# Will this change to a Trainium2 kernel pass its check?

The kernel runs 3 model parts in a row (nemotron, olmoe, olmo) on the 8 cores of one Trainium2 chip. It is written with Tile and Bass and kept as a source tree under src/, which a build step joins into one file. The check builds it, runs it in the instruction-level simulator with the race detector on, and compares the outputs with a reference. The source before the change passes.

## The change

~~~diff
--- a/src/common/stream.py
+++ b/src/common/stream.py
@@ -9,6 +9,7 @@
     into: object = None
     piece: int | None = None
 SHORT = 2048
+PORTION = 2048
 class Loads(list):
     def take(self, area, name, src, piece=None):
         tile = area.tile([*src.shape], BF16, name)
@@ -18,6 +19,13 @@
         return self.take(area, name, weights.rearrange("(p k) c -> p k c", k=n), piece)
 def short(loads):
     return [one._replace(piece=SHORT) for one in loads]
+def portions(load, limit):
+    into, src = load.tile[:] if load.into is None else load.into, load.src
+    row = 2
+    for n in into.shape[2:]:
+        row *= n
+    step = max(1, limit // row)
+    return [(into[:, k : k + step], src[:, k : k + step]) for k in range(0, into.shape[1], step)]
 class Stream:
     def __init__(self, tc):
         self.tc, self.issued = tc, 0
@@ -26,8 +34,8 @@
     def aside(self, loads):
         for one in loads:
             self.tc.nc.scalar.dma_start(out=one.tile[:] if one.into is None else one.into, in_=one.src)
-    def issue(self, name, loads, after=()):
-        sync, done, count = self.tc.nc.sync, {}, Counter()
+    def issue(self, name, loads, after=(), ahead=None):
+        sync, done, count, under_way = self.tc.nc.sync, {}, Counter(), []
         with self.tc.tile_critical(name=f"load_{name}", done=done) as section:
             for entry in loads:
                 together = entry if isinstance(entry, list) else [entry]
@@ -36,10 +44,18 @@
                 if count[lane]:
                     sync.wait_ge(lane, count[lane])
                 for one in together:
+                    if ahead and len(together) == 1:
+                        for into, src in portions(one, PORTION):
+                            if len(under_way) >= ahead:
+                                sync.wait_ge(*under_way.pop(0))
+                            sync.dma_start(out=into, in_=src).then_inc(lane, 16)
+                            count[lane] += 16
+                            under_way.append((lane, count[lane]))
+                        continue
                     into = one.tile[:] if one.into is None else one.into
                     cut = {} if one.piece is None else {"max_dma_last_dim": one.piece}
                     sync.dma_start(out=into, in_=one.src, **cut).then_inc(lane, 16)
-                count[lane] += 16 * len(together)
+                    count[lane] += 16
                 landed = {one.tile[:].tensor.name: one.tile for one in together}
                 done[lane, count[lane]] = self.latest[lane] = [*landed.values()]
         wait_for(self.tc, section, after, "DMA engines reserved for the exchange")
--- a/src/nemotron/schedule.py
+++ b/src/nemotron/schedule.py
@@ -30,7 +30,7 @@
         attention.attention(L)
 def project_and_share(L):
     second_head = L.exchange.sends_into(L.heads[1].mix.every)
-    L.stream.issue("nemotron_second", weights.up_proj(L, (0, 6, 8), (1, 0, 2), (1, 2, 4)), after=second_head)
+    L.stream.issue("nemotron_second", weights.up_proj(L, (0, 6, 8), (1, 0, 1)), after=second_head)
     norm2.gains2(L)
     oproj.project_out(L)
     area = L.area("x2")
@@ -38,7 +38,7 @@
     L.part = Box("part", [2, 2, T], BF16, L.mid, L.mid, stacked=True)
     with L.exchange.block(NO + 1, [box.every for box in (*L.x2, L.part)], barrier="x2"):
         last = oproj.send_x2(L)
-    cuts = [(1, 4, 6), (1, 6, 8)] + [(2, r, r + 2) for r in range(0, CORES, 2)]
+    cuts = [(1, 1, 2)] + [(1, r, r + 2) for r in range(2, CORES, 2)] + [(2, r, r + 2) for r in range(0, CORES, 2)]
     L.stream.issue("nemotron_third", weights.up_proj(L, *cuts) + weights.down_proj(L), after=[last])
 def up_projection(L):
     L.keep_warm("up")
--- a/src/olmoe/config.py
+++ b/src/olmoe/config.py
@@ -18,7 +18,7 @@
 SCORE_SCALE = 0.088388348
 NEG = -1.0e30
 BARRIER = "olmoe"
-WARM = {"x": 6, "gain": 1, "rms": 6, "q": 6, "sums": 8, "rows": 16, "x2": 40, "up": 8, "hidden": 46}
+WARM = {"x": 6, "gain": 1, "rms": 6, "q": 0, "sums": 8, "rows": 16, "x2": 40, "up": 8, "hidden": 46}
 SHARDS = {name: BY_COLUMN for name in ("w_q", "w_k", "w_v")} | {
     "w_o": BY_ROW, "g_qn": BY_ENTRY, "g_kn": BY_ENTRY, "w_gate": BY_MATRIX, "w_up": BY_MATRIX,
     "w_down": ("core_a", None, ("core_b", "hbm")),
--- a/src/olmoe/schedule.py
+++ b/src/olmoe/schedule.py
@@ -16,7 +16,7 @@
     L.stream.issue("olmoe_q_k", [weights.row_loads(L)] + short(L.attention_loads[:2]))
 def second_loads(L, x):
     L.gate_up = {}
-    L.stream.issue("olmoe_first", L.attention_loads[2:] + weights.gate_up_loads(L, 0), after=x.sent)
+    L.stream.issue("olmoe_first", L.attention_loads[2:] + weights.gate_up_loads(L, 0), after=x.sent, ahead=3)
 def attend(L, x):
     L.sums = Box("sums", [2, T], F32, L.attention, L.inbox, stacked=True)
     L.x2 = L.inbox.tile([T, D], BF16, "x2")
@@ -44,14 +44,14 @@
         L.keep_warm("sums")
         attention.norm_factors(L)
         attention.attend(L)
-        L.stream.issue("olmoe_gate", weights.gate_up_loads(L, 1, ("w_gate",)))
+        L.stream.issue("olmoe_gate", weights.gate_up_loads(L, 1, ("w_gate",)), ahead=3)
         outproj.send_partial_rows(L)
         constants.spread_gates(L)
         constants.spread_expert_gain(L)
         routing.assign_slots(L)
         routing.slots_on_partitions(L)
         overflow.count_tokens(L)
-        L.stream.issue("olmoe_up", weights.gate_up_loads(L, 1, ("w_up",)))
+        L.stream.issue("olmoe_up", weights.gate_up_loads(L, 1, ("w_up",)), ahead=3)
         L.keep_warm("rows")
         outproj.send_residual_rows(L, x)
         L.keep_warm("x2")
@@ -67,7 +67,7 @@
     experts.gather_tokens(L)
     experts.token_rms(L)
     experts.gate_up_half(L, 0, wait=lambda: None)
-    L.stream.issue("olmoe_down", weights.down_loads(L))
+    L.stream.issue("olmoe_down", weights.down_loads(L), ahead=3)
     routing.slot_scales(L)
     experts.gate_up_half(L, 1, wait=lambda: L.keep_warm("up"))
     experts.hidden_rows(L)
~~~

## Review

The diff's largest hunk rewrites Stream.issue in src/common/stream.py. How does the source before the change choose a lane, place its waits, and hand the done counts to tile_critical?

~~~text
$ cat -n src/common/stream.py | sed -n '1,60p'
1	from collections import Counter
2	from typing import NamedTuple
3	from src.common.base import BF16
4	from src.common.order import wait_for
5	LANES = 10
6	class Load(NamedTuple):
7	    tile: object
8	    src: object
9	    into: object = None
10	    piece: int | None = None
11	SHORT = 2048
12	class Loads(list):
13	    def take(self, area, name, src, piece=None):
14	        tile = area.tile([*src.shape], BF16, name)
15	        self.append(Load(tile, src, piece=piece))
16	        return tile
17	    def matrix(self, area, name, weights, n, piece=None):
18	        return self.take(area, name, weights.rearrange("(p k) c -> p k c", k=n), piece)
19	def short(loads):
20	    return [one._replace(piece=SHORT) for one in loads]
21	class Stream:
22	    def __init__(self, tc):
23	        self.tc, self.issued = tc, 0
24	        self.lanes = [tc.alloc_semaphore(f"lane{k}") for k in range(LANES)]
25	        self.latest = {}
26	    def aside(self, loads):
27	        for one in loads:
28	            self.tc.nc.scalar.dma_start(out=one.tile[:] if one.into is None else one.into, in_=one.src)
29	    def issue(self, name, loads, after=()):
30	        sync, done, count = self.tc.nc.sync, {}, Counter()
31	        with self.tc.tile_critical(name=f"load_{name}", done=done) as section:
32	            for entry in loads:
33	                together = entry if isinstance(entry, list) else [entry]
34	                lane = self.lanes[self.issued % LANES]
35	                self.issued += 1
36	                if count[lane]:
37	                    sync.wait_ge(lane, count[lane])
38	                for one in together:
39	                    into = one.tile[:] if one.into is None else one.into
40	                    cut = {} if one.piece is None else {"max_dma_last_dim": one.piece}
41	                    sync.dma_start(out=into, in_=one.src, **cut).then_inc(lane, 16)
42	                count[lane] += 16 * len(together)
43	                landed = {one.tile[:].tensor.name: one.tile for one in together}
44	                done[lane, count[lane]] = self.latest[lane] = [*landed.values()]
45	        wait_for(self.tc, section, after, "DMA engines reserved for the exchange")
~~~

Lines 34-44 of src/common/stream.py show one lane per entry, a wait at 37 before a lane is reused in the same section, and done keyed by the lane's running count after the entry; where self.latest is read was not shown. Under the diff, portions of one entry share a lane, and the new wait names a partial count while up to two later portions may be in flight. What do the docs say of semaphore order and DMA increments?

~~~text
$ grep -rnE '[Ss]emaphore.*(race|ambig|order)|race.*[Ss]emaphore|same (queue|ring).*(order|FIFO|complete)|(complete|finish).*(in order|out of order)|FIFO' docs
(library or docs, not printed)
~~~

The search pointed to docs/trainium-docs/engines/05-dma-engines.md, line 131 on ordering of a hardware queue and line 147 on engines that finish independently, each adding one to the count. From the diff's partial waits: what do these lines say of two transfers in flight on one semaphore, and of a wait at a count below their sum?

~~~text
$ cat -n docs/trainium-docs/engines/05-dma-engines.md | sed -n '128,188p'
(library or docs, not printed)
~~~

Lines 147-152 answer that engines finish independently and that, of two transfers in flight on one semaphore, the later can fill the earlier one's count, so a partial wait is ambiguous. That hazard could arise where one olmoe entry is cut in several portions. From gate_up_loads and down_loads in the diff: where are they?

~~~text
$ grep -rnE 'gate_up_loads|down_loads|attention_loads|\.latest|stream\.issue|def up_proj|def down_proj' src
src/nemotron/schedule.py:16:    L.stream.issue("nemotron_first", [*loads, weights.second_norm(L)])
src/nemotron/schedule.py:33:    L.stream.issue("nemotron_second", weights.up_proj(L, (0, 6, 8), (1, 0, 2), (1, 2, 4)), after=second_head)
src/nemotron/schedule.py:42:    L.stream.issue("nemotron_third", weights.up_proj(L, *cuts) + weights.down_proj(L), after=[last])
src/nemotron/schedule.py:43:def up_projection(L):
src/nemotron/schedule.py:55:def down_projection(L, x):
src/nemotron/weights.py:11:    L.stream.issue("nemotron_x", [Load(tile, x[b], into=tile[0:TH]) for b, tile in enumerate(L.x)])
src/nemotron/weights.py:41:def up_proj(L, *cuts):
src/nemotron/weights.py:47:def down_proj(L):
src/common/stream.py:25:        self.latest = {}
src/common/stream.py:44:                done[lane, count[lane]] = self.latest[lane] = [*landed.values()]
src/olmoe/schedule.py:15:    L.attention_loads = weights.attention_loads(L)
src/olmoe/schedule.py:16:    L.stream.issue("olmoe_q_k", [weights.row_loads(L)] + short(L.attention_loads[:2]))
src/olmoe/schedule.py:19:    L.stream.issue("olmoe_first", L.attention_loads[2:] + weights.gate_up_loads(L, 0), after=x.sent)
src/olmoe/schedule.py:47:        L.stream.issue("olmoe_gate", weights.gate_up_loads(L, 1, ("w_gate",)))
src/olmoe/schedule.py:54:        L.stream.issue("olmoe_up", weights.gate_up_loads(L, 1, ("w_up",)))
src/olmoe/schedule.py:70:    L.stream.issue("olmoe_down", weights.down_loads(L))
src/olmoe/weights.py:19:def attention_loads(L):
src/olmoe/weights.py:24:def gate_up_loads(L, c, names=("w_gate", "w_up")):
src/olmoe/weights.py:33:def down_loads(L):
src/olmo/schedule.py:38:    L.stream.issue("olmo_q", [weights.row_loads(L)] + short(L.qkv_loads[:1]))
src/olmo/schedule.py:41:    L.stream.issue("olmo_early_keys", loads, after=halves.sent)
src/olmo/schedule.py:44:    L.stream.issue("olmo_cache", loads)
src/olmo/schedule.py:67:    L.stream.issue("olmo_gate_up", weights.w_o_gate_up_loads(L))
src/olmo/schedule.py:74:    L.stream.issue("olmo_down", weights.down_loads(L))
src/olmo/weights.py:26:def w_o_gate_up_loads(L):
src/olmo/weights.py:36:def down_loads(L):
src/olmo/out.py:26:    landed = [*sum(L.stream.latest.values(), []), L.row_b, L.row_g, *[box.every for box in boxes], L.z_all, L.d_all]
~~~

The documentation lines state the hardware side; what the check's simulator reports for a wait that several increments can reach was not shown there. From the diff's wait_ge on a lane with later portions in flight: which library lines name a semaphore race?

~~~text
$ grep -rnE '[Ss]emaphore race|sem(aphore)?_race|SemaphoreRace|detect_race|race_detect' lib/concourse
(library or docs, not printed)
~~~

The src listing answers that src/olmoe/weights.py defines attention_loads at 19, gate_up_loads at 24 and down_loads at 33, and src/olmo/out.py:26 reads latest; the library listing pointed to lib/concourse/race_detector.pyi:42, SemaphoreRace. Shapes and entries were not shown. What dimensions and grouping do the olmoe functions produce?

~~~text
$ cat -n src/olmoe/weights.py | sed -n '1,50p'
1	from src.common.base import BF16
2	from src.common.rows import ROWS
3	from src.common.stream import Load, Loads
4	from src.olmoe.config import DC, HL, KT, X, XC, XT
5	def row_loads(L):
6	    ins, area = L.ins, L.area("rows")
7	    L.rows = {}
8	    def rows16(name, shape, src):
9	        L.rows[name] = area.tile([ROWS, *shape], BF16, f"rows_{name}")
10	        return Load(L.rows[name], src)
11	    by_eight = "(a j) f -> a (j f)"
12	    loads = [rows16("g_a", [128], ins["g_a"].rearrange("(a f) -> a f", a=ROWS))]
13	    loads += [rows16(name, [8 * 64], ins[name].rearrange(by_eight, a=ROWS)) for name in ("cos", "sin")]
14	    L.gqk_row = area.tile([1, 2, DC], BF16, "gqk_row")
15	    loads += [Load(L.gqk_row, ins[g][:].unsqueeze(0), into=L.gqk_row[:, i]) for i, g in enumerate(("g_qn", "g_kn"))]
16	    loads.append(rows16("gates", [8 * X], ins["gates"].rearrange(by_eight, a=ROWS)))
17	    loads.append(rows16("g_m", [2, 64], ins["g_m"].rearrange("(c a f) -> a c f", c=2, a=ROWS)))
18	    return loads
19	def attention_loads(L):
20	    area, loads = L.area("qkvo"), Loads()
21	    L.w_q, L.w_k, L.w_v = (loads.matrix(area, name, L.ins[name], KT) for name in ("w_q", "w_k", "w_v"))
22	    L.w_o = loads.take(area, "w_o", L.ins["w_o"].rearrange("(h p) c -> p h c", h=HL))
23	    return loads
24	def gate_up_loads(L, c, names=("w_gate", "w_up")):
25	    if "w_gate" in names:
26	        L.gate_up_area = L.area("second" if c else "first")
27	    loads = Loads()
28	    for n in names:
29	        source = L.ins[n].rearrange("x (c p j) f -> x c p j f", c=2, j=8)
30	        for e in range(XC):
31	            L.gate_up[n, e, c] = loads.take(L.gate_up_area, f"{n}{e}_{c}", source[e, c])
32	    return loads
33	def down_loads(L):
34	    area, loads, L.w_down = L.area("down"), Loads(), {}
35	    for x in range(XT):
36	        src = L.ins["w_down"][x].rearrange("(p k) d -> p k d", k=4)
37	        n = 4 if x < XT - 1 else 2
38	        for i in range(0, 4, n):
39	            tile = loads.take(area, f"w_down{x}_{i}", src[:, i : i + n])
40	            L.w_down |= {(x, i + j): tile[:, j] for j in range(n)}
41	    return loads
~~~

Lines 19-41 of src/olmoe/weights.py answer that each load is a single three-dimensional entry, with eight rows for gate and up tiles and two or four for w_down, so several portions can share a lane; how many depends on the row widths, which were not shown. From SemaphoreRace at race_detector.pyi:42: do the lines around it state under which condition the check raises it?

~~~text
$ cat -n lib/concourse/race_detector.pyi | sed -n '1,80p'
(library or docs, not printed)
~~~

The stub lines name the class SemaphoreRace and its parent, and did not show the condition that raises it. From the same class name, in the documentation: which lines state the rule for waits below the total of increments in flight?

~~~text
$ grep -rnE 'SemaphoreRace|semaphore race|in flight (on|share)|share one semaphore|different (DMAs|increments)|ambiguous' docs
(library or docs, not printed)
~~~

This search of the documentation printed no line beyond 05-dma-engines.md:152 that states the rule, and the semaphore hazard still needs the real portion counts. From DC and KT in src/olmoe/weights.py and the WARM hunk of the diff: how are the sizes given, and where is keep_warm?

~~~text
$ grep -rnE '\b(DC|KT|XC|XT|HL|DI|TH|NO|CORES)\b.* = |def keep_warm|WARM|\.warm\b|keep_warm\("q"|w_gate"|w_v"' src
src/nemotron/config.py:7:KT = D // 128
src/nemotron/config.py:8:NO = 3
src/nemotron/config.py:13:TH = 96
src/nemotron/config.py:17:XC = KT // XB
src/nemotron/config.py:27:WARM = {"x": 80, "c": 6, "halves": 5, "heads": 4, "last_head": 10, "w_o": 26, "up": 44}
src/nemotron/config.py:28:SHARDS = {name: BY_COLUMN for name in ("w_q", "w_k", "w_v", "w_o", "w_up")} | {"w_down": BY_ROW}
src/nemotron/plan.py:3:from src.nemotron.config import WARM
src/nemotron/plan.py:39:    idle_matmuls, idle_columns = WARM, 128
src/nemotron/weights.py:31:    w_k, w_q, w_v = (by_partition(L.ins[name]) for name in ("w_k", "w_q", "w_v"))
src/common/base.py:8:CORES = 8
src/common/layer.py:12:        self.warm = Warm(tc.nc, self.constants)
src/common/layer.py:21:        self.stream, self.exchange, self.warm = program.stream, program.exchange, program.warm
src/common/layer.py:35:    def keep_warm(self, name, behind=None):
src/common/layer.py:40:            self.warm(self.idle_matmuls[name], ps, self.idle_columns, behind)
src/olmoe/experts.py:37:    for n, (ps, w) in enumerate(((L.ps_g, "w_gate"), (L.ps_u, "w_up"))):
src/olmoe/config.py:4:DC = D // CORES
src/olmoe/config.py:6:HL = 2
src/olmoe/config.py:9:XC = X // CORES
src/olmoe/config.py:11:XT = XC * TEAM
src/olmoe/config.py:16:KT = D // 128
src/olmoe/config.py:21:WARM = {"x": 6, "gain": 1, "rms": 6, "q": 6, "sums": 8, "rows": 16, "x2": 40, "up": 8, "hidden": 46}
src/olmoe/config.py:22:SHARDS = {name: BY_COLUMN for name in ("w_q", "w_k", "w_v")} | {
src/olmoe/config.py:23:    "w_o": BY_ROW, "g_qn": BY_ENTRY, "g_kn": BY_ENTRY, "w_gate": BY_MATRIX, "w_up": BY_MATRIX,
src/olmoe/overflow.py:60:        for n in ("w_gate", "w_up"):
src/olmoe/schedule.py:34:        L.keep_warm("q")
src/olmoe/schedule.py:47:        L.stream.issue("olmoe_gate", weights.gate_up_loads(L, 1, ("w_gate",)))
src/olmoe/plan.py:3:from src.olmoe.config import WARM
src/olmoe/plan.py:35:    idle_matmuls = WARM
src/olmoe/weights.py:21:    L.w_q, L.w_k, L.w_v = (loads.matrix(area, name, L.ins[name], KT) for name in ("w_q", "w_k", "w_v"))
src/olmoe/weights.py:24:def gate_up_loads(L, c, names=("w_gate", "w_up")):
src/olmoe/weights.py:25:    if "w_gate" in names:
src/olmo/config.py:4:DC = D // 128
src/olmo/config.py:5:HL = 2
src/olmo/config.py:28:WARM = {"keys": 5, "a": 28, "b": 27, "z": 12, "y": 3}
src/olmo/config.py:29:SHARDS = {name: BY_COLUMN for name in ("w_q", "w_k", "w_v", "w_o", "w_gate", "w_up")}
src/olmo/plan.py:3:from src.olmo.config import WARM
src/olmo/plan.py:30:    idle, idle_matmuls = "flips", WARM
src/olmo/weights.py:19:    L.w_q, L.w_k, L.w_v = (loads.matrix(area, name, L.ins[name], DC) for name in ("w_q", "w_k", "w_v"))
src/olmo/weights.py:31:        for name, chunks, area in (("w_gate", L.w_gate, gates), ("w_up", L.w_up, ups if k < 2 else late_ups)):
~~~

The listing places keep_warm at src/common/layer.py:35 and its call for q at src/olmoe/schedule.py:34; it gives DC and XC over CORES and KT as D over 128, with D and X not shown. From line 35: with zero idle matmuls, does keep_warm still open a PSUM tile?

~~~text
$ cat -n src/common/layer.py | sed -n '8,50p'
8	        self.tc, self.nc, self.arena = tc, tc.nc, arena
9	        self.ins, self.outs = ins, outs
10	        self.stream, self.exchange = Stream(tc), Exchange(tc)
11	        self.constants = Constants(tc.nc, arena.area("constants"))
12	        self.warm = Warm(tc.nc, self.constants)
13	class Layer:
14	    name = None
15	    areas = ()
16	    rings = ()
17	    idle = "idle"
18	    idle_matmuls, idle_columns = {}, 512
19	    def __init__(self, program, out):
20	        self.tc, self.nc, self.arena = program.tc, program.nc, program.arena
21	        self.stream, self.exchange, self.warm = program.stream, program.exchange, program.warm
22	        self.constants = program.constants
23	        self.ident, self.ident_f, self.ones, self.ones_f = self.constants.squares
24	        prefix = self.name + "_"
25	        self.ins = {k.removeprefix(prefix): v for k, v in program.ins.items() if k.startswith(prefix)}
26	        self.out = out
27	        for span in self.areas:
28	            setattr(self, span, self.area(span))
29	        for ring in self.rings:
30	            setattr(self, ring, self.arena.ring(f"{self.name}.{ring}"))
31	    def area(self, span):
32	        return self.arena.area(f"{self.name}.{span}")
33	    def bank(self, name, k=None, dtype=F32, shape=None):
34	        return self.arena.bank(f"{self.name}.{name}", k, dtype, shape)
35	    def keep_warm(self, name, behind=None):
36	        own = f"idle_{name}"
37	        at = own if f"{self.name}.{own}" in self.arena.plan.banks else self.idle
38	        if self.idle_matmuls[name]:
39	            ps = getattr(self, at).tile([128, 512], F32, "warm") if at in self.rings else self.bank(at)
40	            self.warm(self.idle_matmuls[name], ps, self.idle_columns, behind)
41	def input_shards(**layers):
42	    return {f"{layer}_{name}": axes for layer, shards in layers.items() for name, axes in shards.items()}
~~~

Line 38 of src/common/layer.py answers that a zero count opens no PSUM tile and calls no matmul, which closes the direct part of the WARM change. From up_proj and down_proj in the nemotron hunks: do the new cuts still load each row block?

~~~text
$ cat -n src/nemotron/weights.py | sed -n '24,62p'
24	    nc.scalar.preload_act_table_set(LN_EXP)
25	def second_norm(L):
26	    L.gb2_rows = rows = L.mid.tile([KT, 2, 128], BF16, "gb2_rows")
27	    source = {name: L.ins[name][:].rearrange("(k p) -> k p", p=128) for name in ("g_m", "b_m")}
28	    return [Load(rows, source[name], into=rows[:, i, :]) for i, name in enumerate(("g_m", "b_m"))]
29	def k_q_v(L):
30	    kv, q, loads = L.area("kv"), L.area("q"), Loads()
31	    w_k, w_q, w_v = (by_partition(L.ins[name]) for name in ("w_k", "w_q", "w_v"))
32	    cuts = [divmod(4 * k, XC) for k in range(KT // 4)]
33	    L.w_k = [loads.take(kv, f"w_k{b}", w_k[:, b]) for b in range(XB)]
34	    L.w_q = [loads.take(q, f"w_q{k}", w_q[:, b, c : c + 4]) for k, (b, c) in enumerate(cuts)]
35	    L.w_v = [loads.take(kv, f"w_v{b}", w_v[:, b]) for b in range(XB)]
36	    return loads
37	def out_proj(L):
38	    area, w_o, loads = L.area("o"), L.ins["w_o"].rearrange("(r h p) f -> h p r f", r=CORES, h=HEADS), Loads()
39	    L.w_o = [loads.take(area, f"w_o{h}", w_o[h]) for h in range(HEADS)]
40	    return loads
41	def up_proj(L, *cuts):
42	    w_up, loads = L.ins["w_up"].rearrange("(r n p) f -> n p r f", r=CORES, n=NO), Loads()
43	    for n, lo, hi in cuts:
44	        tile = loads.take(L.up, f"w_up{n}_{lo}", w_up[n][:, lo:hi])
45	        L.w_up |= {(n, r): tile[:, r - lo] for r in range(lo, hi)}
46	    return loads
47	def down_proj(L):
48	    area, w_down, loads = L.area("down"), L.ins["w_down"].rearrange("(i p) f -> p i f", p=128), Loads()
49	    L.w_down = []
50	    for g, cuts in enumerate(DOWN_CUTS):
51	        columns = w_down[:, :, g * 1024 : (g + 1) * 1024]
52	        L.w_down.append([loads.take(area, f"w_down{g}_{lo}", columns[:, lo:hi]) for lo, hi in zip(cuts, cuts[1:])])
53	    return loads
~~~

Lines 41-46 of src/nemotron/weights.py with the cuts in the diff show that the second cuts load rows (0, 6-8) and (1, 0-1), and the third cuts rows (1, 1-2) through (1, 6-8), so no row block is lost; readers of those tiles and their placement stay unread. From DC and KT: which sizes decide whether a w_v entry is cut in more than one portion?

~~~text
$ cat -n src/olmoe/config.py | sed -n '1,26p'
1	from src.common.base import BY_COLUMN, BY_ENTRY, BY_MATRIX, BY_ROW, CORES
2	T = 128
3	D = 2048
4	DC = D // CORES
5	TR = T // CORES
6	HL = 2
7	HD = 128
8	X = 32
9	XC = X // CORES
10	TEAM = 4
11	XT = XC * TEAM
12	DT = D // TEAM
13	HALF = DT // 2
14	F = 512
15	CAP = 32
16	KT = D // 128
17	EPS = 1e-05
18	SCORE_SCALE = 0.088388348
19	NEG = -1.0e30
20	BARRIER = "olmoe"
21	WARM = {"x": 6, "gain": 1, "rms": 6, "q": 6, "sums": 8, "rows": 16, "x2": 40, "up": 8, "hidden": 46}
22	SHARDS = {name: BY_COLUMN for name in ("w_q", "w_k", "w_v")} | {
23	    "w_o": BY_ROW, "g_qn": BY_ENTRY, "g_kn": BY_ENTRY, "w_gate": BY_MATRIX, "w_up": BY_MATRIX,
24	    "w_down": ("core_a", None, ("core_b", "hbm")),
25	}
~~~

src/olmoe/config.py gives D 2048 and KT 16, and DC = 2048 / 8 = 256. With DC the likely column count of a w_v shard, one row is 2 * 256 = 512 bytes, the step is 2048 / 512 = 4, and 16 / 4 = 4 portions share a lane. Open: the condition for SemaphoreRace, and the placement and readers of nemotron's w_up tiles. Does the check report the partial wait?

## Verdict

1. The change cuts olmoe entries into portions on one lane, at most three under way, and waits for the oldest portion's count. It also regroups nemotron's w_up loads and sets WARM q to 0.
2. Before, each entry went on one lane: stream.py:36-37 waited for the lane's whole count before more increments in that section, and line 44 published the lane's running count after the entry. No wait_ge in Stream.issue named a count that later transfers in flight could fill.
3. Now w_v likely has 4 portions (KT 16, DC 256, 512 bytes a row, step 4) at lane counts 16, 32, 48 and 64. Before the fourth, sync waits for 16 while the second and third may be in flight on that lane. 05-dma-engines.md:147-152 says that engines finish independently and a later transfer's increments can fill such a count. This weighs most: the wait can be met by different increments. The published total of 64 remains sound.
4. WARM q of 0: layer.py:38 skips the PSUM tile and the matmuls. Closed for keep_warm itself; the effect on timing was not examined.
5. nemotron w_up: weights.py:41-46 with the new cuts covers rows 0-8 of n = 1 once. Coverage is closed; placement and readers were not read, so this is open, of low weight.
6. The condition that raises SemaphoreRace was not read and stays open. The likely outcome is a report on a lane of olmoe_first.

Forecast: semaphore race.

## The check

~~~text
tile_stack_nemotron_olmoe_olmo_b.py: 50 modules, 2653 lines
E   concourse.bass_interp.WorkerRaceCondition: Worker process crashed during simulation: 1 (exit code 1), 2 (exit code 1), 3 (exit code 1), 4 (exit code 1), 5 (exit code 1), 6 (exit code 1), 7 (exit code 1), 8 (exit code 1)
E   Worker 1 raised bass_rust.SemaphoreRace: SP (I-3063) waits for semaphore $103 lane2 >= 80, which can be met by SP (I-3059) (incremented it to 80) and also by SP (I-3061) (incremented it to 112): on hardware the wait may pass after either.
E   (The other workers' errors are in this exception's `raised`, and on stderr.)
1 failed
~~~

## Finding the cause

The run answers that the partial wait is reported: SP (I-3063) waits for lane2 >= 80, met by I-3059 (to 80) and I-3061 (to 112). A cure would spread portions over lanes, so a tile would lie under several done keys. From done in the diff's tile_critical call: where does the library define it?

~~~text
$ grep -rnE 'def tile_critical|done=|done: |\bdone\[|in done\b|done\.items' lib/concourse/tile.py
(nothing)
~~~

The search in lib/concourse/tile.py printed no line, so the definition stands elsewhere or in a stub. From the same tile_critical call of the diff: in which library file is the section with its done argument described?

~~~text
$ grep -rnE 'tile_critical\(|\bdone\b.*(tile|sem|count|section)' lib/concourse
(library or docs, not printed)
~~~

The listing answers that lib/concourse/tile_rust.pyi:849 declares tile_critical. From there: may several done keys name one tile?

~~~text
$ cat -n lib/concourse/tile_rust.pyi | sed -n '849,928p'
(library or docs, not printed)
~~~

Line 854 gives done as a mapping from a semaphore and a count to a list of access patterns; whether one tile may stand under several keys was not shown. From that parameter name: which documentation lines explain done, its counts and keys?

~~~text
$ grep -rnE 'done=|`done`|done semaphore|`done\[' docs
(library or docs, not printed)
~~~

The search pointed to docs/trainium-docs/programming-models/02-tile.md, and its line 147 answers that a tile listed under more than one key counts as done with once every one of those values has been reached, and that values are measured from the section's entry. From lines 140-160 there: may sections share a lane?

~~~text
$ cat -n docs/trainium-docs/programming-models/02-tile.md | sed -n '134,166p'
(library or docs, not printed)
~~~

Lines 147 and 157 of 02-tile.md answer that a tile may stand under several keys, that values are measured from the section's entry, and that different sections may use one listed semaphore, so lanes may be shared between sections. Line 166 opens the kernel's own duties. Which of those would bind portions spread over several lanes?

~~~text
$ cat -n docs/trainium-docs/programming-models/02-tile.md | sed -n '166,190p'
(library or docs, not printed)
~~~

The earlier listing showed src/olmo/out.py:26 joining the values of stream.latest over all lanes. From that line: what is the list used for?

~~~text
$ cat -n src/olmo/out.py | sed -n '14,50p'
14	    parts = L.more_work.tile([B, 2], F32, "ss_parts")
15	    for n in range(2):
16	        nc.vector.tensor_reduce(parts[:, n : n + 1], half[n], AX.XY, ALU.add)
17	    for n in range(2):
18	        nc.vector.tensor_tensor(L.ss_m[64 * n : 64 * n + B], parts[:, 0:1], parts[:, 1:2], ALU.add)
19	    inverse_sqrt(nc, L.ss_m[:], L.ss_m[:], L.eps, 1.0 / D)
20	    nc.vector.scalar_tensor_tensor(L.res[:ROWS2], bf16_rows(L.d_all), L.ss_m[:], L.x1n[:ROWS2], ALU.mult, ALU.add)
21	    for n, queue in enumerate((nc.sync, nc.scalar)):
22	        rows = L.res[64 * n : 64 * n + B].rearrange("b r n -> b (r n)")
23	        queue.dma_start(out=L.out[:, 1024 * n : 1024 * (n + 1)], in_=rows)
24	def settle_all(L):
25	    boxes = (L.ss, L.a, L.b)
26	    landed = [*sum(L.stream.latest.values(), []), L.row_b, L.row_g, *[box.every for box in boxes], L.z_all, L.d_all]
27	    settle_program(L.tc, landed, [*[box.mine for box in boxes], L.z_mine, L.d_mine, L.v_new])
~~~

Lines 26-27 of src/olmo/out.py answer that latest is flattened into landed and handed to settle_program; how a repeated tile is treated was not shown, while lines 168-169 of 02-tile.md ask the kernel to list true values and to put its own waits or drains between instructions of the body. From settle_program: what does it do with each tile of that list?

~~~text
$ grep -rnE 'settle_program|landed|\.issued|\.lanes|def wait_for|clobber_nop|keepalive_nop' src
src/common/stream.py:31:        self.tc, self.issued = tc, 0
src/common/stream.py:32:        self.lanes = [tc.alloc_semaphore(f"lane{k}") for k in range(LANES)]
src/common/stream.py:42:                lane = self.lanes[self.issued % LANES]
src/common/stream.py:43:                self.issued += 1
src/common/stream.py:59:                landed = {one.tile[:].tensor.name: one.tile for one in together}
src/common/stream.py:60:                done[lane, count[lane]] = self.latest[lane] = [*landed.values()]
src/common/order.py:2:def wait_for(tc, inst, others, reason):
src/common/order.py:13:def settle_program(tc, landed, sent):
src/common/order.py:15:    sp.keepalive_nop([sp.lower_ap(t[:]) for t in landed])
src/common/order.py:16:    sp.clobber_nop([sp.lower_ap(t[:]) for t in sent])
src/olmo/out.py:4:from src.common.order import settle_program
src/olmo/out.py:26:    landed = [*sum(L.stream.latest.values(), []), L.row_b, L.row_g, *[box.every for box in boxes], L.z_all, L.d_all]
src/olmo/out.py:27:    settle_program(L.tc, landed, [*[box.mine for box in boxes], L.z_mine, L.d_mine, L.v_new])
~~~

The grep answers that settle_program at src/common/order.py:13-16 reads each landed tile in a keepalive_nop; no line printed shows special treatment of a repeated tile, so that is likely harmless. By 02-tile.md:147 and 157 several keys per tile and shared lanes are allowed. Does giving each portion its own turn of the ten lanes remove the ambiguous wait?

SP (I-3063) waits for lane2 >= 80, which I-3059 (to 80) and I-3061 (to 112) can both meet. In Stream.issue the change sends all portions of one entry on one lane, and with ahead=3 it appends (lane, count) for each and waits for the oldest while later portions on that lane are in flight: sync.wait_ge(*under_way.pop(0)). The engines of a transfer finish independently (05-dma-engines.md:147-152), so the increments of two transfers in flight on one lane can mix. The wait before a lane's reuse, formerly stream.py:36-37, stands once per entry and not per portion. The patch moves to the next lane for each further portion, waits for that lane's earlier count in the section if there is one, and publishes the entry's tile under each lane, which 02-tile.md:147 defines as finished when all are reached.

~~~diff
--- a/src/common/stream.py
+++ b/src/common/stream.py
@@ -45,7 +45,13 @@
                     sync.wait_ge(lane, count[lane])
                 for one in together:
                     if ahead and len(together) == 1:
-                        for into, src in portions(one, PORTION):
+                        for k, (into, src) in enumerate(portions(one, PORTION)):
+                            if k:
+                                done[lane, count[lane]] = self.latest[lane] = [one.tile]
+                                lane = self.lanes[self.issued % LANES]
+                                self.issued += 1
+                                if count[lane]:
+                                    sync.wait_ge(lane, count[lane])
                             if len(under_way) >= ahead:
                                 sync.wait_ge(*under_way.pop(0))
                             sync.dma_start(out=into, in_=src).then_inc(lane, 16)
~~~

The semaphore race on lane2 should go away, since at most three portions are under way on ten lanes and each lane is waited for before reuse. The check likely passes; the remaining doubt is the shifted lane order across sections and the nemotron w_up regrouping.

~~~text
tile_stack_nemotron_olmoe_olmo_b.py: 50 modules, 2659 lines
Relative error of output 0 in the simulator: 6.282e-03
Relative error of output 1 in the simulator: 7.243e-03
Relative error of output 2 in the simulator: 8.839e-03
1 passed
~~~

## Why

With `ahead=3`, the change in `Stream.issue` of src/common/stream.py put all portions of an entry on one lane semaphore, so `sync` could wait for the oldest portion's count after later portions had been issued on that lane. The first run raised SemaphoreRace: SP's wait for lane2 >= 80 could be met by I-3059 (to 80) and also by I-3061 (to 112). The message does not name the load. The version that gives each further portion the next lane, with a wait before reuse and a `done` key per lane, passed; the runs do not separate these parts.

Here the `wait_ge` calls of `Stream.issue` held where each named the whole count issued so far on its lane in that section, and the reported failure came where later increments had already been issued on that lane.

Read before the verdict: src/common/stream.py:1-60, docs/trainium-docs/engines/05-dma-engines.md:128-188, src/olmoe/weights.py:1-50, lib/concourse/race_detector.pyi:1-80, src/common/layer.py:8-50, src/nemotron/weights.py:24-62, src/olmoe/config.py:1-26.
